# Will this change to a Trainium2 kernel pass its check?

The kernel runs 3 model parts in a row (jina, sd15, granite350) on the 8 cores of one Trainium2 chip. It is written with Tile and Bass and kept as a source tree under src/, which a build step joins into one file. The check builds it, runs it in the instruction-level simulator with the race detector on, and compares the outputs with a reference. The source before the change passes.

## The change

~~~diff
--- a/src/common/consts.py
+++ b/src/common/consts.py
@@ -10,17 +10,26 @@
     c.eye, c.ones = r.place("eye", [128, 128]), r.place("ones", [128, 128])
     c.ramp = r.place("ramp", [128, 128], F32)
     c.sign = r.place("sign", [128, 1], F32)
+    c.sign_row, c.own_row = r.place("sign_row", [1, 1], F32), r.place("own_row", [1, 4])
     c.eps = {e: r.place(f"eps{e}", [128, 1], F32) for e in (1e-05, 1e-06)}
     c.raw = [r.place(f"vec_raw{i}", [128, 128]) for i in range(2)]
     c.vec = [r.place(f"vec{i}", [128, 128], F32) for i in range(2)]
     return c
 def load_own(k):
-    sign = k.nc.inline_tensor(np.repeat(np.array([[1.0], [-1.0]], np.float32), 128, axis=1), name="sign_table")
-    slope = k.ins["jina_slope"][:].partition_broadcast(128)
+    c = k.const
+    sign = k.nc.inline_tensor(np.array([[1.0], [-1.0]], np.float32), name="sign_table")
     k.stream.load("load_own", [
-        (k.const.sign, k.const.sign[:], sign[bass.ds(k.parity, 1), :].rearrange("a p -> p a")),
-        (k.jina.slope_b, k.jina.slope_b[:], slope),
+        (c.sign_row, c.sign_row[:], sign[bass.ds(k.parity, 1), :]), (c.own_row, c.own_row[:, 0:3], k.ins["jina_slope"][:].unsqueeze(0)),
     ])
+def spread_own(k, bank):
+    c, slope = k.const, k.jina.slope
+    with Section(k, "own", c.sign_row, c.own_row, c.ones, c.sign, slope, bank) as s:
+        d = s.dve(k.dve.tensor_copy(out=c.own_row[:, 3:4], in_=c.sign_row[:]))
+        k.pe.wait_ge(s.DVE, d)
+        n = s.pe(k.pe.matmul(bank[:, 0:4], lhsT=c.ones[0:1, :], rhs=c.own_row[:], start=True, stop=True))
+        k.dve.wait_ge(s.PE, n)
+        s.dve(k.dve.tensor_scalar(out=slope[:], in0=bank[:, 0:3], scalar1=-1.0, scalar2=None, op0=ALU.mult))
+        s.dve(k.dve.tensor_copy(out=c.sign[:], in_=bank[:, 3:4]))
 def make(k):
     c = k.const
     with Section(k, "consts", *c.eps.values()) as s:
--- a/src/granite/load.py
+++ b/src/granite/load.py
@@ -8,8 +8,8 @@
     return w, w[:], k.ins[f"granite350_w_{name}"][:, :].rearrange(TILED, p=128)
 def past_keys(k, half, after):
     k.stream.load("g_load_keys", _past(k, "k", k.granite.past)[2 * half : 2 * half + 2], after=after)
-def past_values(k, after):
-    k.stream.load("g_load_values", _past(k, "v", k.granite.values), after=after)
+def past_values(k, first, last, after):
+    k.stream.load("g_load_values", _past(k, "v", k.granite.values)[first:last], after=after)
 def weights(k, names, after):
     t = k.granite
     tensors = {"q": t.wq, "k": t.wk, "v": t.wv, "o": t.wo, "gate": t.w_gate, "up": t.w_up, "down": t.w_down}
--- a/src/jina/attend.py
+++ b/src/jina/attend.py
@@ -12,9 +12,7 @@
         s.act(k.act.activation(out=t.gap[:, 1, :], in_=t.gap[:, 1, :], func=ACT.Abs, bias=k.const.sign[:]))
 def biases(k):
     t = k.jina
-    with Section(k, "j_bias", t.gap, t.slope, t.slope_b, *t.bias) as s:
-        d = s.dve(k.dve.tensor_scalar(out=t.slope[:], in0=t.slope_b[:], scalar1=-1.0, scalar2=None, op0=ALU.mult))
-        k.dve.wait_ge(s.DVE, d)
+    with Section(k, "j_bias", t.gap, t.slope, *t.bias) as s:
         for c in range(3):
             s.dve(k.dve.tensor_scalar(out=t.bias[c][:], in0=t.gap[:], scalar1=t.slope[:, c : c + 1], scalar2=None, op0=ALU.mult))
 def window(slot):
@@ -25,15 +23,17 @@
         for i, slot in enumerate(p.part.slots) for c in range(3)
     ]
 def scores(k, u, bank):
-    t, b = k.jina, u.b
+    t = k.jina
     rows = slice(64, 128) if u.c == 1 else slice(0, 64)
     q, key = (t.q_c, t.k_c) if u.c == 2 else (t.q_ab, t.k_ab)
-    both = lambda ap: ap.rearrange("p (a j) -> p a j", a=2)
-    with Section(k, "j_scores", q, key, t.bias[u.c], t.s[b], t.low[b]) as s:
+    with Section(k, "j_scores", q, key, bank) as s:
         for lo, hi in ((0, 512), (512, 768)):
             last = k.pe.matmul(bank[:, lo:hi], lhsT=q[rows, 128 * u.slot : 128 * u.slot + 128], rhs=key[rows, lo:hi], start=True, stop=True)
-        n = s.pe(last)
-        k.dve.wait_ge(s.PE, n)
+        s.pe(last)
+def weigh(k, u, bank):
+    t, b = k.jina, u.b
+    both = lambda ap: ap.rearrange("p (a j) -> p a j", a=2)
+    with Section(k, "j_weigh", t.bias[u.c], t.s[b], t.low[b]) as s:
         d = s.dve(k.dve.tensor_tensor_reduce(
             out=both(t.s[b][:]), in0=both(bank[:, 0:768]), in1=t.bias[u.c][:, :, window(u.slot)],
             scale=-1.0, scalar=3.0e38, op0=ALU.add, op1=ALU.min, accum_out=t.low[b][:],
@@ -42,14 +42,16 @@
         k.act.wait_ge(s.DVE, d)
         a = s.act(k.act.activation(out=t.p[b][:], in_=t.s[b][:], func=ACT.Exp, bias=t.low[b][:], scale=-1.0, accum_out=t.sum[b][:]))
         s.out(s.ACT, a, t.p[b], t.sum[b])
+def invert(k, u):
+    t, b, diag = k.jina, u.b, k.jina.diag[u.d]
+    with Section(k, "j_invert", t.sum[b], t.inv[b], diag, k.const.eye) as s:
+        d = s.dve(k.dve.reciprocal(out=t.inv[b][:], in_=t.sum[b][:]))
+        k.dve.wait_ge(s.DVE, d)
+        s.dve(k.dve.tensor_scalar(out=diag[:], in0=k.const.eye[:], scalar1=t.inv[b][:], scalar2=None, op0=ALU.mult))
 def turn(k, u):
     t, b, b4, b5, pt, diag = k.jina, u.b, k.ps.b4, k.ps.b5, k.jina.pt[u.d], k.jina.diag[u.d]
-    with Section(k, "j_turn", pt, t.sum[b], t.inv[b], k.const.eye) as s:
+    with Section(k, "j_turn", pt) as s:
         at = lambda j: slice(128 * j, 128 * j + 128)
-        d = s.dve(k.dve.reciprocal(out=t.inv[b][:], in_=t.sum[b][:]))
-        k.dve.wait_ge(s.DVE, d)
-        d = s.dve(k.dve.tensor_scalar(out=diag[:], in0=k.const.eye[:], scalar1=t.inv[b][:], scalar2=None, op0=ALU.mult))
-        k.pe.wait_ge(s.DVE, d)
         for j in range(4):
             last = mm.turn(k, b4[:, at(j)], t.p[b][:, at(j)], diag[:])
         n = s.pe(last)
--- a/src/jina/load.py
+++ b/src/jina/load.py
@@ -9,7 +9,10 @@
     x = k.ins["jina_x"][:, :].rearrange("(s p two) f -> two s p f", two=2, p=128)
     mine, other = (x[bass.ds(at, 1)][0] for at in (k.parity, k.sp.snap(1 - k.parity)))
     slots = [(t.x[i], t.x[i][:], (mine if i < 3 else other)[i % 3]) for i in range(6)]
-    k.stream.load("j_load_x", [*slots, _weight(k, t.wq, "q"), _weight(k, t.wv, "v")])
+    k.stream.load("j_load_x", slots)
+def others(k):
+    t = k.jina
+    k.stream.load("j_load_wqv", [_weight(k, t.wq, "q"), _weight(k, t.wv, "v")])
 def own(k):
     t, ins = k.jina, k.ins
     loads, at = [], 0
--- a/src/jina/plan.py
+++ b/src/jina/plan.py
@@ -26,7 +26,6 @@
     third = r.place("j_s2", [128, D], F32), r.place("j_p2", [128, D])
     r.used = after
     t.slope = r.place("j_slope", [128, 3], F32)
-    t.slope_b = r.place("j_slope_b", [128, 3])
     t.bias = [r.place(f"j_bias{c}", [128, 2, 640], F32) for c in range(3)]
     t.k_ab, t.k_c = r.place("j_k_ab", [128, D]), r.place("j_k_c", [64, D])
     t.q_ab, t.q_c = r.place("j_q_ab", [128, 384]), r.place("j_q_c", [64, 384])
--- a/src/jina/qkv.py
+++ b/src/jina/qkv.py
@@ -6,6 +6,10 @@
     t = k.jina
     with Section(k, "j_turn_x", *t.x, t.x_t, k.const.eye, k.ps.P0, k.ps.P1) as s:
         _turn(k, s)
+def keys(k):
+    t = k.jina
+    with Section(k, "j_keys", t.x_t, t.wk, k.ps.P0) as s:
+        s.pe(_features(k, k.ps.P0, t.wk, 0, 128, 768))
 def project(k):
     t, ps = k.jina, k.ps
     used = (t.x_t, t.wq, t.wk, t.wv, t.k_ab, t.k_c, t.q_ab, t.q_c, t.v, k.const.vec[0], ps.P0, ps.P1, ps.b4, ps.b5, ps.b6, ps.b7)
@@ -32,8 +36,6 @@
 def _project(k, s):
     t, ps = k.jina, k.ps
     col = lambda name, i, rows: vectors.column(k, name, i, rows)
-    n = s.pe(_features(k, ps.P0, t.wk, 0, 128, 768))
-    k.dve.wait_ge(s.PE, n)
     s.dve(k.dve.tensor_scalar(out=t.k_ab[:], in0=ps.P0[:, 0:768], scalar1=col("jina_b_k", 0, 128), scalar2=None, op0=ALU.add))
     n = s.pe(_features(k, ps.b4, t.wq, 0, 128, 384))
     k.dve.wait_ge(s.PE, n)
--- a/src/schedule.py
+++ b/src/schedule.py
@@ -41,7 +41,7 @@
     warm(k, pair, 3, 512)
 def _begin(k):
     name = lambda layer: [n for n, _ in layer]
-    t = k.jina
+    t, ps = k.jina, k.ps
     j_load.keys(k)
     consts.make(k)
     k.dve.memset(k.sd15.wcq[:, :, 640:688], 0.0)
@@ -52,128 +52,133 @@
     k.parity = k.sp.snap(k.pid & 1)
     j_load.positions(k)
     consts.load_own(k)
+    j_load.others(k)
     vectors.load(k, name(jina.VECTORS)[:3], "act")
     ffn.table(k, ffn.LOGS)
-    warm(k, k.ps.b7, 10)
+    warm(k, ps.b7, 10)
     vectors.load(k, name(jina.VECTORS)[3:], "sp")
+    j_qkv.turn(k)
+    j_qkv.keys(k)
+    consts.spread_own(k, ps.b6)
     j_attend.gaps(k)
-    j_qkv.turn(k)
-    vectors.make(k, 0, k.ps.b7)
+    vectors.make(k, 0, ps.b7)
     vectors.load(k, name(sd15.VECTORS + granite.VECTORS), "act")
     j_load.own(k)
     s_load.memory(k)
     s_load.own(k, None)
     s_load.cross(k, None)
     g_keys.shift_table(k)
+    j_qkv.project(k)
     j_attend.biases(k)
-    j_qkv.project(k)
     g_load.past_keys(k, 0, None)
-    g_load.past_keys(k, 1, None)
 def _jina(k):
     t, ps = k.jina, k.ps
     crit, rest = t.crit, t.rest
-    a, b, c = j_attend.scores, j_attend.turn, j_attend.mix
+    s, x, r, b, c = (lambda i, *bank, f=f: f(k, u[i], *bank) for f in (j_attend.scores, j_attend.weigh, j_attend.invert, j_attend.turn, j_attend.mix))
     u = j_attend.units(crit, 0) + j_attend.units(rest, 3)
-    a(k, u[0], ps.P0), a(k, u[1], ps.P1), warm(k, ps.b6, 3), a(k, u[2], ps.P0), warm(k, ps.b6, 2)
-    b(k, u[0]), warm(k, ps.b6, 1), c(k, u[0]), b(k, u[1]), warm(k, ps.b6, 1), c(k, u[1]), b(k, u[2]), warm(k, ps.b6, 1), c(k, u[2])
+    s(0, ps.P0), s(1, ps.P1), x(0, ps.P0), x(1, ps.P1), s(2, ps.P0), r(0), r(1), b(0), x(2, ps.P0)
+    c(0), b(1), r(2), c(1), b(2), c(2)
     exchange.scatter(k, crit.mix_in[:], crit.mix[:])
     j_mixer.own_rows(k)
-    s_memory.make(k)
-    a(k, u[3], ps.P0), warm(k, ps.P1, 4, 512)
+    s(3, ps.P0), x(3, ps.P0), warm(k, ps.P1, 4, 512)
     j_mixer.project(k, crit)
     _norm(k, j_mixer.job(k, crit, "a"), ps.P1)
     exchange.gather(k, crit.all[:], crit.x1_b[:].rearrange(FLAT))
-    exchange.gather(k, k.sd15.cross[:], k.sd15.pack[:], "side")
     ffn.table(k, ffn.TANH)
     j_mixer.add_bias(k, crit)
-    a(k, u[4], ps.P0), a(k, u[5], ps.P1), b(k, u[3]), c(k, u[3]), b(k, u[4]), c(k, u[4]), a(k, u[6], ps.P0)
+    r(3), b(3), s(4, ps.P0), x(4, ps.P0), c(3), s(5, ps.P1), x(5, ps.P1), s(6, ps.P0), x(6, ps.P0)
     s_load.feed(k, crit.all)
+    g_load.past_keys(k, 1, None)
     banks = (ps.P1[:, 0:512], 0), (ps.P1[:, 512:1024], 1), (ps.b6[:], 2)
     ffn.whole(k, j_mixer.net(k, crit), (ps.P1, ps.b6), banks)
     ffn.table(k, ffn.LOGS)
     exchange.scatter(k, crit.sums[:], crit.all[:])
-    b(k, u[5]), a(k, u[7], ps.P0), c(k, u[5]), b(k, u[6]), c(k, u[6])
+    r(4), r(5), b(4), c(4), b(5), r(6), c(5), b(6), c(6)
     vectors.make(k, 1, ps.b4)
     j_mixer.total(k, crit)
     _norm(k, j_mixer.job(k, crit, "m"), ps.P1)
 def _sd15(k):
     t, ps, rest, crit = k.sd15, k.ps, k.jina.rest, k.jina.crit
     every, sums = t.all[:, :, 0:160], t.sums[:, :, 0:160]
-    a, b, c, u = j_attend.scores, j_attend.turn, j_attend.mix, j_attend.units(rest, 3)
+    u = j_attend.units(rest, 3)[4:]
+    s, x, r, b, c = (lambda i, *bank, f=f: f(k, u[i - 7], *bank) for f in (j_attend.scores, j_attend.weigh, j_attend.invert, j_attend.turn, j_attend.mix))
     net = j_mixer.net(k, rest)
     _norm(k, s_own.first_job(k, crit.y_t), ps.P1)
     exchange.gather(k, every, t.h[:].rearrange(FLAT))
-    b(k, u[4]), c(k, u[4]), a(k, u[5], ps.P0)
+    s(7, ps.P0), x(7, ps.P0), s(8, ps.P0), x(8, ps.P0), r(7), b(7), c(7)
     s_own.residual(k, crit.y_t)
-    rows_out.turn(k, crit.y_t, crit.y, 6, 32, ps.P0)
-    rows_out.send(k, "j_crit", crit.y, 32, 768, k.outs[0][0:256, :])
     s_own.scores(k)
-    b(k, u[5]), c(k, u[5])
+    g_load.weights(k, "q", t.qk)
+    r(8), b(8), c(8)
     exchange.scatter(k, rest.mix_in[:], rest.mix[:], "side")
-    g_load.weights(k, "qkv", t.qk)
     s_own.values(k)
     exchange.scatter(k, sums, every)
+    s_memory.make(k)
+    exchange.gather(k, k.sd15.cross[:], k.sd15.pack[:], "side")
+    rows_out.turn(k, crit.y_t, crit.y, 6, 32, ps.P0)
     j_mixer.project(k, rest)
-    norm.layer(k, j_mixer.job(k, rest, "a"))
-    exchange.gather(k, rest.all[:], rest.x1_b[:].rearrange(FLAT), "side")
-    g_load.weights(k, "o", t.sums)
+    g_load.weights(k, "kvo", t.sums)
     s_cross.total(k)
     _norm(k, s_cross.job(k, "c"), ps.P1)
-    ffn.table(k, ffn.TANH)
+    norm.center(k, j_mixer.job(k, rest, "a"))
     s_cross.add_bias(k, "sd15_b_co")
     s_cross.scores(k)
-    ffn.part_gate(k, net, 0)
+    norm.finish(k, j_mixer.job(k, rest, "a"))
+    exchange.gather(k, rest.all[:], rest.x1_b[:].rearrange(FLAT), "side")
     s_cross.values(k)
-    ffn.part_up(k, net, 0)
-    ffn.table(k, ffn.LOGS)
     s_cross.project(k)
     g_keys.rotation(k)
     _norm(k, s_cross.job(k, "m"), ps.P1)
     exchange.gather(k, every, t.h[:].rearrange(FLAT))
+    rows_out.send(k, "j_crit", crit.y, 32, 768, k.outs[0][0:256, :])
     ffn.table(k, ffn.TANH)
     s_cross.add_bias(k, "sd15_b_down")
     j_mixer.add_bias(k, rest)
-    ffn.part_gate(k, net, 1), ffn.part_up(k, net, 1)
-    g_load.past_values(k, t.all)
+    ffn.part_gate(k, net, 0), ffn.part_up(k, net, 0)
+    g_load.past_values(k, 0, 3, t.all)
     ffn.whole(k, s_feed.net(k), (ps.P1, ps.b6, ps.b7), ((ps.b7[:], 0), (ps.P1[:, 0:512], 0), (ps.P1[:, 512:1024], 1)))
     exchange.scatter(k, sums, every)
-    ffn.part_gate(k, net, 2), ffn.part_up(k, net, 2)
-    ffn.table(k, ffn.LOGS)
-    g_keys.turn(k, 0)
+    ffn.part_gate(k, net, 1), ffn.part_up(k, net, 1)
+    g_load.past_values(k, 3, 4, t.sums)
+    g_load.weights(k, ("gate", "up", "down"), None)
     s_feed.total(k)
 def _granite(k):
     t, ps, rest, crit = k.granite, k.ps, k.jina.rest, k.jina.crit
     every, sums = t.all[:, :, 0:128], t.sums[:, :, 0:128]
     net = j_mixer.net(k, rest)
     g_project.start(k, k.sd15.y_t)
+    ffn.table(k, ffn.LOGS)
     norm.rms(k, g_project.job(k, "a"))
-    g_keys.turn(k, 1), g_keys.turn(k, 2)
-    g_load.weights(k, ("gate", "up", "down"), k.sd15.y_t)
-    rows_out.turn(k, k.sd15.y_t, k.sd15.y, 5, 32, ps.P0)
-    rows_out.send(k, "s", k.sd15.y, 32, 640, k.outs[1][:, :])
+    for i in range(3):
+        g_keys.turn(k, i)
     g_project.project(k)
     for i in range(3, 8):
         g_keys.turn(k, i)
+    ffn.table(k, ffn.TANH)
     g_attend.scores(k)
-    warm(k, ps.P0, 4)
+    ffn.part_gate(k, net, 2)
     g_attend.weights(k)
-    warm(k, ps.P0, 2)
+    ffn.part_up(k, net, 2)
     g_attend.values(k)
-    for m in range(6):
-        ffn.part_down(k, net, m)
-    exchange.scatter(k, rest.sums[:], rest.all[:], "side")
+    rows_out.turn(k, k.sd15.y_t, k.sd15.y, 5, 32, ps.P0)
+    rows_out.send(k, "s", k.sd15.y, 32, 640, k.outs[1][:, :])
+    ffn.table(k, ffn.LOGS)
     g_feed.out_project(k)
     norm.rms(k, g_project.job(k, "m"))
     exchange.gather(k, every, t.h[:].rearrange(FLAT))
     ffn.table(k, ffn.TANH)
+    for m in range(6):
+        ffn.part_down(k, net, m)
     ffn.whole(k, g_feed.net(k), (ps.P1, ps.b6, ps.b7), ((ps.b6[:], 0), (ps.b7[:], 0)))
     exchange.scatter(k, sums, every)
+    exchange.scatter(k, rest.sums[:], rest.all[:], "side")
     ffn.table(k, ffn.LOGS)
+    warm(k, ps.P1, 5)
+    g_feed.total(k)
+    rows_out.turn(k, t.y_t, t.y, 8, 16, ps.P1)
+    rows_out.send(k, "g", t.y, 16, 1024, k.outs[2][:, :], parity=False, stream=None)
     j_mixer.total(k, rest)
     norm.layer(k, j_mixer.job(k, rest, "m"))
     rows_out.turn(k, rest.y_t, rest.y, 6, 64, ps.P0)
-    g_feed.total(k)
-    rows_out.turn(k, t.y_t, t.y, 8, 16, ps.P0)
-    rows_out.send(k, "g", t.y, 16, 1024, k.outs[2][:, :], parity=False, stream=None)
     rows_out.send(k, "j_rest", rest.y, 64, 768, k.outs[0][256:768, :])
 
~~~

## Review

The diff removes j_slope_b from src/jina/plan.py and leaves j_bias and j_k_ab placed after it. That shifts every later offset in the region. This read of the plan asks where those tiles are placed, what r.used is reset to, and which other tiles share the bytes.

~~~text
$ cat -n src/jina/plan.py | sed -n '1,75p'
1	from types import SimpleNamespace
2	from src.common.arena import F32
3	from src.jina.config import CRIT, D, HIDDEN, REST, TILES
4	def place(arena):
5	    t = SimpleNamespace(crit=SimpleNamespace(part=CRIT), rest=SimpleNamespace(part=REST))
6	    _attention(t, arena.region("jina_attn"))
7	    w = arena.region("jina_weights")
8	    t.wo_ab, t.wo_c = (w.place(f"j_wo_{x}", [128, 4, D]) for x in ("ab", "c"))
9	    t.w_gate, t.w_up = (w.place(f"j_w_{x}", [128, TILES, HIDDEN]) for x in ("gate", "up"))
10	    t.w_down = w.place("j_w_down", [128, HIDDEN // 128, D])
11	    r = arena.region("jina_rows")
12	    for p in (t.crit, t.rest):
13	        _rows(p, r)
14	        _feed(p, r)
15	    t.xo = r.place("j_xo", [96, D])
16	    t.xo_t = r.place("j_xo_t", [128, TILES, 96], F32)
17	    t.y_s = r.place("s_y", [32, 640])
18	    return t
19	def _attention(t, r):
20	    t.x = [r.place(f"j_x{i}", [128, D]) for i in range(6)]
21	    t.x_t = r.place("j_x_t", [128, TILES, D])
22	    t.wq, t.wk, t.wv = (r.place(f"j_w{x}", [128, TILES, 192]) for x in "qkv")
23	    at = r.used
24	    t.gap = r.place("j_gap", [128, 2, 640], F32)
25	    after, r.used = r.used, at
26	    third = r.place("j_s2", [128, D], F32), r.place("j_p2", [128, D])
27	    r.used = after
28	    t.slope = r.place("j_slope", [128, 3], F32)
29	    t.slope_b = r.place("j_slope_b", [128, 3])
30	    t.bias = [r.place(f"j_bias{c}", [128, 2, 640], F32) for c in range(3)]
31	    t.k_ab, t.k_c = r.place("j_k_ab", [128, D]), r.place("j_k_c", [64, D])
32	    t.q_ab, t.q_c = r.place("j_q_ab", [128, 384]), r.place("j_q_c", [64, 384])
33	    t.v = r.place("j_v", [128, 6, 192])
34	    t.s = [*(r.place(f"j_s{i}", [128, D], F32) for i in range(2)), third[0]]
35	    t.p = [*(r.place(f"j_p{i}", [128, D]) for i in range(2)), third[1]]
36	    t.pt = [r.place(f"j_pt{i}", [128, D]) for i in range(2)]
37	    t.diag = [r.place(f"j_diag{i}", [128, 128]) for i in range(2)]
38	    t.low, t.sum, t.inv = ([r.place(f"j_{x}{i}", [128, 1], F32) for i in range(3)] for x in ("low", "sum", "inv"))
39	def _rows(p, r):
40	    n, rows = p.part.name, p.part.rows
41	    p.mix = r.place(f"j_mix_{n}", [128, 8, rows])
42	    p.mix_in = r.place(f"j_mix_in_{n}", [128, 8, rows])
43	    p.x1 = r.place(f"j_x1_{n}", [128, TILES, rows], F32)
44	    p.x1_b = r.place(f"j_x1_b_{n}", [128, TILES, rows])
45	    p.all = r.place(f"j_all_{n}", [128, 8, TILES * rows])
46	    p.sums = r.place(f"j_sums_{n}", [128, 8, TILES * rows])
47	    p.y_t = r.place(f"j_y_t_{n}", [128, TILES, rows])
48	    p.y = r.place(f"j_y_{n}", [rows, D])
49	    p.z, p.c, p.w = (r.place(f"j_{x}_{n}", [128, TILES, rows], F32) for x in "zcw")
50	    p.z_b, p.q = (r.place(f"j_{x}_{n}", [128, TILES, rows]) for x in ("z_b", "q"))
51	    p.r = r.place(f"j_r_{n}", [128, 2, rows], F32)
52	def _feed(p, r):
53	    n, rows = p.part.name, p.part.count
54	    p.scratch = r.used
55	    p.big = [[r.place(f"j_f{i}{j}_{n}", [128, rows], F32) for i in range(3)] for j in range(2 if rows == 256 else 1)]
56	    p.hid = [r.place(f"j_hid{m}_{n}", [128, rows]) for m in range(3)]
~~~

The plan shows j_s2 and j_p2 lying on j_gap (4608 of 5120 bytes), with j_slope_b in front of three biases. Which tiles share by region is not shown there. The plan names src.common.arena; this read asks how place, region and rounding decide offsets, and how overlays by region are set.

~~~text
$ cat -n src/common/arena.py | sed -n '1,75p'
1	from types import SimpleNamespace
2	from concourse import mybir
3	F32, BF16 = mybir.dt.float32, mybir.dt.bfloat16
4	SIZE = 212768
5	BANK = 512
6	KB = 1024
7	MAP = {
8	    "const": (0, 6),
9	    "jina_weights": (6, 27),
10	    "granite_feed": (6, 12),
11	    "jina_rows": (33, 60),
12	    "jina_attn": (93, 66),
13	    "sd15_rows": (93, 6.25),
14	    "granite_past": (99.25, 16),
15	    "granite_wq": (119, 16),
16	    "granite_wo": (135, 16),
17	    "granite_wkv": (151, 8),
18	    "sd15_weights": (159, 31),
19	    "granite_values": (159, 16),
20	    "granite_rows": (176, 13),
21	    "granite_rotation": (206, 1.75),
22	    "granite_keys": (190, 16),
23	    "sd15_memory": (190, 6),
24	}
25	class Region:
26	    def __init__(self, arena, start, size):
27	        self.arena, self.start, self.size, self.used = arena, start, size, 0
28	    def place(self, name, shape, dtype=BF16):
29	        nbytes = 4 if dtype == F32 else 2
30	        for n in shape[1:]:
31	            nbytes *= n
32	        at = self.used
33	        self.used = -(-(at + nbytes) // 32) * 32
34	        assert self.used <= self.size, f"{name}: {self.used} bytes, the region has {self.size}"
35	        return self.arena.nc.alloc_sbuf_tensor_at(name, list(shape), dtype, offset=self.arena.base + self.start + at)
36	class Arena:
37	    def __init__(self, nc):
38	        self.nc = nc
39	        self.base = -(-nc.sbuf_base // 32) * 32
40	        nc.alloc_sbuf_tensor("arena", [128, SIZE], mybir.dt.uint8)
41	        self.ps = SimpleNamespace()
42	        for i in range(2):
43	            setattr(self.ps, f"P{i}", nc.alloc_psum_tensor(f"P{i}", [128, 2 * BANK], F32))
44	        for i in range(4, 8):
45	            setattr(self.ps, f"b{i}", nc.alloc_psum_tensor(f"b{i}", [128, BANK], F32))
46	        self.consts = self.region("const")
47	    def region(self, name, skip=0):
48	        start, size = (int(n * KB) for n in MAP[name])
49	        assert start + size <= SIZE, name
50	        return Region(self, start + skip, size - skip)
~~~

Arena places by byte: jina_attn covers 93 to 159 KB and granite_past, granite_wq, granite_wo and granite_wkv lie inside it, so early weight loads may hit j_p2, the biases or j_p. The diff loads q ahead of r(8) and b(8). Which buffer does unit 8 use, and which waits do weigh, invert, turn and mix hold?

~~~text
$ cat -n src/jina/attend.py | sed -n '1,80p'
1	from types import SimpleNamespace
2	from concourse import mybir
3	from src.common import mm, vectors
4	from src.common.section import Section
5	ACT, ALU = mybir.ActivationFunctionType, mybir.AluOpType
6	def gaps(k):
7	    t = k.jina
8	    with Section(k, "j_gaps", t.gap, k.const.sign) as s:
9	        n = s.pool(k.pool.iota(t.gap[:], [[0, 2], [2, 640]], base=-512, channel_multiplier=-2, allow_small_or_imprecise_dtypes=True))
10	        k.act.wait_ge(s.POOL, n)
11	        s.act(k.act.activation(out=t.gap[:, 0, :], in_=t.gap[:, 0, :], func=ACT.Abs))
12	        s.act(k.act.activation(out=t.gap[:, 1, :], in_=t.gap[:, 1, :], func=ACT.Abs, bias=k.const.sign[:]))
13	def biases(k):
14	    t = k.jina
15	    with Section(k, "j_bias", t.gap, t.slope, t.slope_b, *t.bias) as s:
16	        d = s.dve(k.dve.tensor_scalar(out=t.slope[:], in0=t.slope_b[:], scalar1=-1.0, scalar2=None, op0=ALU.mult))
17	        k.dve.wait_ge(s.DVE, d)
18	        for c in range(3):
19	            s.dve(k.dve.tensor_scalar(out=t.bias[c][:], in0=t.gap[:], scalar1=t.slope[:, c : c + 1], scalar2=None, op0=ALU.mult))
20	def window(slot):
21	    return slice(256 - 128 * slot, 640 - 128 * slot)
22	def units(p, first):
23	    return [
24	        SimpleNamespace(p=p, i=i, slot=slot, c=c, b=(first + 3 * i + c) % 3, d=(first + 3 * i + c) % 2)
25	        for i, slot in enumerate(p.part.slots) for c in range(3)
26	    ]
27	def scores(k, u, bank):
28	    t, b = k.jina, u.b
29	    rows = slice(64, 128) if u.c == 1 else slice(0, 64)
30	    q, key = (t.q_c, t.k_c) if u.c == 2 else (t.q_ab, t.k_ab)
31	    both = lambda ap: ap.rearrange("p (a j) -> p a j", a=2)
32	    with Section(k, "j_scores", q, key, t.bias[u.c], t.s[b], t.low[b]) as s:
33	        for lo, hi in ((0, 512), (512, 768)):
34	            last = k.pe.matmul(bank[:, lo:hi], lhsT=q[rows, 128 * u.slot : 128 * u.slot + 128], rhs=key[rows, lo:hi], start=True, stop=True)
35	        n = s.pe(last)
36	        k.dve.wait_ge(s.PE, n)
37	        d = s.dve(k.dve.tensor_tensor_reduce(
38	            out=both(t.s[b][:]), in0=both(bank[:, 0:768]), in1=t.bias[u.c][:, :, window(u.slot)],
39	            scale=-1.0, scalar=3.0e38, op0=ALU.add, op1=ALU.min, accum_out=t.low[b][:],
40	        ))
41	        s.out(s.DVE, d, bank)
42	        k.act.wait_ge(s.DVE, d)
43	        a = s.act(k.act.activation(out=t.p[b][:], in_=t.s[b][:], func=ACT.Exp, bias=t.low[b][:], scale=-1.0, accum_out=t.sum[b][:]))
44	        s.out(s.ACT, a, t.p[b], t.sum[b])
45	def turn(k, u):
46	    t, b, b4, b5, pt, diag = k.jina, u.b, k.ps.b4, k.ps.b5, k.jina.pt[u.d], k.jina.diag[u.d]
47	    with Section(k, "j_turn", pt, t.sum[b], t.inv[b], k.const.eye) as s:
48	        at = lambda j: slice(128 * j, 128 * j + 128)
49	        d = s.dve(k.dve.reciprocal(out=t.inv[b][:], in_=t.sum[b][:]))
50	        k.dve.wait_ge(s.DVE, d)
51	        d = s.dve(k.dve.tensor_scalar(out=diag[:], in0=k.const.eye[:], scalar1=t.inv[b][:], scalar2=None, op0=ALU.mult))
52	        k.pe.wait_ge(s.DVE, d)
53	        for j in range(4):
54	            last = mm.turn(k, b4[:, at(j)], t.p[b][:, at(j)], diag[:])
55	        n = s.pe(last)
56	        k.act.wait_ge(s.PE, n)
57	        a = s.act(k.act.copy(out=pt[:, 0:512], in_=b4[:]))
58	        for j in range(2):
59	            last = mm.turn(k, b5[:, at(j)], t.p[b][:, at(4 + j)], diag[:])
60	        n = s.pe(last)
61	        s.out(s.PE, n, t.p[b], diag)
62	        k.dve.wait_ge(s.PE, n)
63	        d = s.dve(k.dve.tensor_copy(out=pt[:, 512:768], in_=b5[:, 0:256]))
64	        s.out(s.ACT, a, b4)
65	        s.out(s.DVE, d, b5)
66	def mix(k, u):
67	    t, p, pt, half = k.jina, u.p, k.jina.pt[u.d], u.p.part.half
68	    bank = k.ps.b5 if u.c == 2 else k.ps.b7
69	    rows = slice(64, 128) if u.c == 1 else slice(0, 64)
70	    out = bank[0:64, 384:512] if u.c == 2 else bank[rows, 0:128]
71	    with Section(k, "j_mix", t.v, bank, *([k.const.vec[0], p.mix] if u.c else [])) as s:
72	        n = s.pe(mm.acc(k, out, ((t.v[:, j, 64 * u.c : 64 * u.c + 64], pt[:, 128 * j : 128 * j + 128]) for j in range(6))))
73	        s.out(s.PE, n, pt)
74	        if u.c == 0:
75	            return
76	        blocks = 128 // half
77	        dst = p.mix[:, blocks * u.i : blocks * (u.i + 1), :]
78	        split = lambda ap: ap.rearrange("p (s i) -> p s i", i=half)
79	        if u.c == 1:
80	            k.act.wait_ge(s.PE, n)
~~~

Unit 8 uses j_p2, which lies inside granite_wq, by (3 + 3*1 + 2) % 3 = 2. The waits that Tile adds are not visible: weigh reads a bank that its Section call does not name but s.out lists at a DVE count (line 41), and s.pe(last) now ends scores with no DVE wait. How does Section treat listed tiles, unlisted tiles and out?

~~~text
$ cat -n src/common/section.py | sed -n '1,80p'
1	class Section:
2	    def __init__(self, k, name, *used):
3	        self.used, self.ended, self.done, self.total = used, [], {}, {}
4	        self.PE, self.ACT, self.DVE, self.POOL = k.sems
5	        self._body = k.tc.tile_critical(name=name, done=self.done)
6	    def __enter__(self):
7	        self._body.__enter__()
8	        return self
9	    def __exit__(self, kind, *rest):
10	        if kind is None:
11	            for sem, n in self.total.items():
12	                self.done.setdefault((sem, n), []).extend(t[:] for t in self.used)
13	        return self._body.__exit__(kind, *rest)
14	    def out(self, sem, count, *tensors):
15	        self.done.setdefault((sem, count), []).extend(t[:] for t in tensors)
16	    def _count(self, sem, inst):
17	        inst.then_inc(sem, 1)
18	        self.total[sem] = self.total.get(sem, 0) + 1
19	        return self.total[sem]
20	    def pe(self, inst):
21	        return self._count(self.PE, inst)
22	    def act(self, inst):
23	        return self._count(self.ACT, inst)
24	    def dve(self, inst):
25	        return self._count(self.DVE, inst)
26	    def pool(self, inst):
27	        return self._count(self.POOL, inst)
~~~

Section wraps tile_critical and gives it a done map: listed tiles end at every semaphore's total, out tiles at one count. What tile_critical waits for on entry, and whether it tracks a tile outside the list, is not shown. Where does the library define it?

~~~text
$ grep -rnE 'tile_critical|critical_done|done\b.*dict|def .*critical' lib/concourse
(library or docs, not printed)
~~~

The grep placed tile_critical in lib/concourse/tile_rust.pyi. This read asks what a body with done waits for on entry, and whether a tile outside the list is tracked.

~~~text
$ cat -n lib/concourse/tile_rust.pyi | sed -n '843,922p'
(library or docs, not printed)
~~~

Those lines gave only the signature: done maps a semaphore and a count to a list of access patterns, and the waiting rule was not shown. The docs may state it. Which waits does a tile_critical with done take on entry and for later readers, and what happens to accesses that the list omits?

~~~text
$ grep -rnE 'done=|done map|in `?done|`done`' docs
(library or docs, not printed)
~~~

The grep pointed to docs/trainium-docs/programming-models/02-tile.md, lines 118 to 160, where done is specified and where omitted tensors placed with alloc_sbuf_tensor_at are treated specially. This read asks what an omitted tile and an early end count mean for waits within a section and between sections.

~~~text
$ cat -n docs/trainium-docs/programming-models/02-tile.md | sed -n '116,166p'
(library or docs, not printed)
~~~

The guide showed that, with done=, body instructions wait for earlier work on their tensors, that listed tiles end at their counts, and that alloc_sbuf_tensor_at tiles with different names on shared bytes are aliases. So the q load ahead of turn(8) is the main hazard: does stream.load, the call behind g_load.weights, place the DMA there or defer it?

~~~text
$ cat -n src/common/stream.py | sed -n '1,60p'
1	class Stream:
2	    def __init__(self, k):
3	        self.k = k
4	        self.rings = {"sp": [k.tc.alloc_semaphore(f"load_sp{i}") for i in range(10)], "act": [k.tc.alloc_semaphore(f"load_act{i}") for i in range(6)]}
5	        self.turn = {"sp": 0, "act": 0}
6	    def load(self, name, loads, queue="sp", after=None):
7	        ring, done, total, own = self.rings[queue], {}, {}, {}
8	        engine = {"sp": self.k.sp, "act": self.k.act}[queue]
9	        if after is not None:
10	            engine.keepalive_nop([engine.lower_ap(after[:])])
11	        with self.k.tc.tile_critical(name=name, done=done):
12	            for tensor, dst, src in loads:
13	                if tensor.name not in own:
14	                    own[tensor.name] = ring[self.turn[queue] % len(ring)], tensor
15	                    self.turn[queue] += 1
16	                    sem = own[tensor.name][0]
17	                    if sem in total:
18	                        engine.wait_ge(sem, total[sem])
19	                sem = own[tensor.name][0]
20	                engine.dma_start(out=dst, in_=src).then_inc(sem, 16)
21	                total[sem] = total.get(sem, 0) + 16
22	            last = {}
23	            for sem, tensor in own.values():
24	                last.setdefault(sem, []).append(tensor)
25	            for sem, tensors in last.items():
26	                done[(sem, total[sem])] = [t[:] for t in tensors]
~~~

Stream.load writes the DMA at the place of the call, in a tile_critical that lists each destination, so Stream itself does not defer the q load. MAP gives granite_wq 119 to 135 KB; its placed tile is not yet shown. Which tile lies in each region, how wide is it, and what else is placed in const?

~~~text
$ grep -rnE 'region\(|\.place\(.*(g_w|granite|g_past|g_val|wq|s_qk|vec|stat)|consts\.place|memset\(.*ones' src
src/schedule.py:27:    k.const = consts.place(k.arena)
src/common/arena.py:46:        self.consts = self.region("const")
src/common/arena.py:47:    def region(self, name, skip=0):
src/common/consts.py:14:    c.raw = [r.place(f"vec_raw{i}", [128, 128]) for i in range(2)]
src/common/consts.py:15:    c.vec = [r.place(f"vec{i}", [128, 128], F32) for i in range(2)]
src/common/consts.py:27:        d = s.dve(k.dve.memset(c.ones[:], 1.0))
src/jina/plan.py:6:    _attention(t, arena.region("jina_attn"))
src/jina/plan.py:7:    w = arena.region("jina_weights")
src/jina/plan.py:11:    r = arena.region("jina_rows")
src/sd15/plan.py:6:    w = arena.region("sd15_weights")
src/sd15/plan.py:13:    m = arena.region("sd15_memory")
src/sd15/plan.py:17:    t.cross = arena.consts.place("s_cross", [128, 8, MEM + WIDTH])
src/sd15/plan.py:18:    _rows(t, arena.region("sd15_rows"))
src/sd15/plan.py:19:    _attention(t, arena.region("jina_rows", jina.crit.scratch))
src/sd15/plan.py:22:    t.qk, t.v_t = r.place("s_qk", [WIDTH, 2 * KEYS]), r.place("s_v_t", [WIDTH, KEYS])
src/granite/plan.py:6:    t.wq = arena.region("granite_wq").place("g_wq", [128, TILES, D])
src/granite/plan.py:7:    w = arena.region("granite_wkv")
src/granite/plan.py:8:    t.wk, t.wv = (w.place(f"g_w{x}", [128, TILES, 256]) for x in "kv")
src/granite/plan.py:9:    f = arena.region("granite_feed")
src/granite/plan.py:10:    t.w_gate, t.w_up = (f.place(f"g_w_{x}", [128, TILES, 256]) for x in ("gate", "up"))
src/granite/plan.py:11:    t.w_down = f.place("g_w_down", [128, 2, D])
src/granite/plan.py:12:    past, keys, values = (arena.region(f"granite_{x}") for x in ("past", "keys", "values"))
src/granite/plan.py:17:    t.wo = arena.region("granite_wo").place("g_wo", [128, TILES, D])
src/granite/plan.py:18:    r = arena.region("granite_rotation")
src/granite/plan.py:21:    _rows(t, arena.region("granite_rows"))
~~~

The regions hold g_wq [128, TILES, D] alone at 119 KB, and consts.py line 27 sets ones to 1.0. Widths depend on D and TILES, and the diff calls norm.center and norm.finish, unseen so far. What are D, TILES and the rest slots, do those functions exist, and how does weights iterate its names?

~~~text
$ grep -rnE '^[A-Z, ]*(D|TILES|REST|CRIT)[A-Z, ]* = |def (center|finish|layer|turn|_part|weights|acc)\b|slots=|for n(ame)? in names|_weight\(k, n|mm\.turn\(k, b' src
src/common/mm.py:1:def acc(k, out, pairs):
src/common/mm.py:6:def turn(k, out, src, eye):
src/common/norm.py:9:def center(k, j):
src/common/norm.py:28:def finish(k, j):
src/common/norm.py:38:def layer(k, j):
src/common/rows_out.py:4:def turn(k, y_t, y, tiles, rows, bank):
src/common/rows_out.py:7:            last = mm.turn(k, bank[0:rows, 128 * m : 128 * m + 128], y_t[:, m, :], k.const.eye[:])
src/common/vectors.py:3:REPEATED = ("granite350_cos", "granite350_sin")
src/common/vectors.py:15:    for name in names:
src/common/vectors.py:30:        n = s.pe(mm.turn(k, bank[:, 0:128], c.raw[tile][:], c.eye[:]))
src/jina/config.py:2:D, TILES, HIDDEN, HEAD = 768, 6, 384, 64
src/jina/config.py:4:SHARDS = {
src/jina/config.py:21:CRIT = Part("crit", 0, 256, (0,))
src/jina/config.py:22:REST = Part("rest", 256, 512, (1, 2))
src/jina/mixer.py:13:            last = mm.turn(k, bank[:, 128 * m : 128 * m + 96], t.xo[:, 128 * m : 128 * m + 128], eye[0:96, 0:96])
src/jina/attend.py:45:def turn(k, u):
src/jina/attend.py:54:            last = mm.turn(k, b4[:, at(j)], t.p[b][:, at(j)], diag[:])
src/jina/attend.py:59:            last = mm.turn(k, b5[:, at(j)], t.p[b][:, at(4 + j)], diag[:])
src/jina/load.py:2:TILED = "(t p) c -> p t c"
src/jina/qkv.py:5:def turn(k):
src/jina/qkv.py:21:            last = mm.turn(k, bank[:, 128 * f : 128 * f + 128], t.x[i][:, 128 * f : 128 * f + 128], k.const.eye[:])
src/sd15/config.py:2:D, TILES, HEADS, WIDTH, ROWS, KEYS, MEM = 640, 5, 8, 80, 32, 256, 128
src/sd15/config.py:4:SHARDS = {
src/sd15/own.py:52:                last = mm.turn(k, bank[:, 128 * g : 128 * g + 128], t.p[:, g, 128 * i : 128 * i + 128], t.diag[g][:])
src/sd15/load.py:1:TILED = "(t p) c -> p t c"
src/build.py:155:LOADED = {}
src/granite/config.py:2:D, TILES, B, KV, GROUP, HEADS, HEAD, PAST, PAIRS = 1024, 8, 16, 4, 4, 16, 64, 256, 64
src/granite/config.py:3:EPS, SCALE, RESIDUAL = 1e-06, 0.0625, 0.263
src/granite/config.py:4:SHARDS = {
src/granite/attend.py:34:def weights(k):
src/granite/load.py:2:TILED = "(t p) c -> p t c"
src/granite/load.py:13:def weights(k, names, after):
src/granite/keys.py:6:def turn(k, i):
src/granite/keys.py:14:                last = mm.turn(k, bank[:, 128 * j : 128 * j + 128], past[:, first + j, :], eye[:])
~~~

REST has slots (1, 2), Jina D is 768, Granite D and TILES are 1024 and 8, and center and finish exist in norm.py; how weights iterates its names was not shown. With j_p2 inside g_wq by bytes, does the simulator or the build report a read through a placement whose bytes another tensor took?

~~~text
$ grep -rnE '(another|other) tensor.{0,60}(bytes|memory|overw|wrote|written)|stale (read|data|alias)|uninit.{0,40}read|(overwritten|clobber).{0,40}alias|alias.{0,50}(overwritten|clobber|stale)' docs
(library or docs, not printed)
~~~

The docs lines did not show whether the simulator or the build reports an overtaken placement, so detection stays likely. The deciding bytes are settled: j_p2 lies inside g_wq, and the q load stands between weigh(8) and turn(8). Does the check on the changed kernel report that turn reads bytes that belong to g_wq?

## Verdict

1. The change splits scores, weigh and invert, moves the Jina biases, and loads g_wq right after s_own.scores, ahead of r(8), b(8), c(8). Before, the "qkv" load followed b and c of that unit.
2. Unit 8 is rest slot index 1, c=2: b=(3+3+2)%3=2 (attend.py 24), so weigh writes j_p2 and turn reads it (attend.py 54, 59).
3. Bytes in jina_attn: j_x 6*1536=9216, j_x_t 9216, three weights of 2304, so j_gap and j_s2 begin at 25344. With j_s2 at 3072 bytes, j_p2 holds 28416 to 29952. g_wq begins at (119-93)*1024=26624 and is 8*1024*2=16384 bytes long, to 43008. It covers j_p2.
4. Stream.load issues the DMA in place (stream.py 20). With done=, Tile treats aliases at the edges of a section as it treats overlapping uses of one tensor (guide 154), so the DMA should wait for weigh(8), and turn(8) for the DMA. A race is unlikely, but the probabilities are gone, and turn reads g_wq bytes as j_p2.
5. Closed: bank, j_s, j_p and j_diag reuse follows listed tiles and aliases (guide 151 to 154); ones is 1.0 (consts.py 27); dropping j_slope_b does not move j_p2.
6. Open: the room left in const, the norm.center and norm.finish banks, the order of collectives, and detection, which the docs grep did not show. Step 4 weighs most: a bad read, likely reported as such.

Forecast: bad read.

## The check

~~~text
tile_stack_jina_sd15_granite350.py: 35 modules, 1460 lines
E   concourse.bass_interp.WorkerFailure: Worker process crashed during simulation: 1 (exit code 1), 2 (exit code 1), 3 (exit code 1), 4 (exit code 1), 5 (exit code 1), 6 (exit code 1), 7 (exit code 1), 8 (exit code 1)
E   Worker 1 raised RuntimeError: Attempt to read data for sbuf tensor timed_kernel/j_p2_118 (id: 31) accessed memory that's potentially conflicting with
E     - timed_kernel/g_wq_233 (debug: Some(OpDebugInfo(OpDebugInfoData { op_name: None, tensorizer_id: None, filename: Some("tile_stack_jina_sd15_granite350.py"), lineno: Some(38), bass_funcname: Some("common_arena__Region.place"), kernel_name: Some("test_tile_stack_jina_sd15_granite350:timed_kernel"), 
E    [len(self.mem_ids) = 189]
E   caused by RuntimeError: in instruction I-1429: OpDebugInfo(OpDebugInfoData { op_name: None, tensorizer_id: None, filename: Some("tile_stack_jina_sd15_granite350.py"), lineno: Some(196), bass_funcname: Some("common_mm__turn"), kernel_name: Some("test_tile_stack_jina_sd15_granite350:timed_kernel"), 
E   (The other workers' errors are in this exception's `raised`, and on stderr.)
1 failed
~~~

## Finding the cause

The run answered the question: worker 1 stopped when mm.turn read j_p2 in bytes that conflict with g_wq. This read looks at _sd15 in the changed schedule: where do the q load and unit 8's calls stand, and which load or exchange stands next to them?

~~~text
$ cat -n src/schedule.py | sed -n '73,142p'
73	    g_load.past_keys(k, 0, None)
74	def _jina(k):
75	    t, ps = k.jina, k.ps
76	    crit, rest = t.crit, t.rest
77	    s, x, r, b, c = (lambda i, *bank, f=f: f(k, u[i], *bank) for f in (j_attend.scores, j_attend.weigh, j_attend.invert, j_attend.turn, j_attend.mix))
78	    u = j_attend.units(crit, 0) + j_attend.units(rest, 3)
79	    s(0, ps.P0), s(1, ps.P1), x(0, ps.P0), x(1, ps.P1), s(2, ps.P0), r(0), r(1), b(0), x(2, ps.P0)
80	    c(0), b(1), r(2), c(1), b(2), c(2)
81	    exchange.scatter(k, crit.mix_in[:], crit.mix[:])
82	    j_mixer.own_rows(k)
83	    s(3, ps.P0), x(3, ps.P0), warm(k, ps.P1, 4, 512)
84	    j_mixer.project(k, crit)
85	    _norm(k, j_mixer.job(k, crit, "a"), ps.P1)
86	    exchange.gather(k, crit.all[:], crit.x1_b[:].rearrange(FLAT))
87	    ffn.table(k, ffn.TANH)
88	    j_mixer.add_bias(k, crit)
89	    r(3), b(3), s(4, ps.P0), x(4, ps.P0), c(3), s(5, ps.P1), x(5, ps.P1), s(6, ps.P0), x(6, ps.P0)
90	    s_load.feed(k, crit.all)
91	    g_load.past_keys(k, 1, None)
92	    banks = (ps.P1[:, 0:512], 0), (ps.P1[:, 512:1024], 1), (ps.b6[:], 2)
93	    ffn.whole(k, j_mixer.net(k, crit), (ps.P1, ps.b6), banks)
94	    ffn.table(k, ffn.LOGS)
95	    exchange.scatter(k, crit.sums[:], crit.all[:])
96	    r(4), r(5), b(4), c(4), b(5), r(6), c(5), b(6), c(6)
97	    vectors.make(k, 1, ps.b4)
98	    j_mixer.total(k, crit)
99	    _norm(k, j_mixer.job(k, crit, "m"), ps.P1)
100	def _sd15(k):
101	    t, ps, rest, crit = k.sd15, k.ps, k.jina.rest, k.jina.crit
102	    every, sums = t.all[:, :, 0:160], t.sums[:, :, 0:160]
103	    u = j_attend.units(rest, 3)[4:]
104	    s, x, r, b, c = (lambda i, *bank, f=f: f(k, u[i - 7], *bank) for f in (j_attend.scores, j_attend.weigh, j_attend.invert, j_attend.turn, j_attend.mix))
105	    net = j_mixer.net(k, rest)
106	    _norm(k, s_own.first_job(k, crit.y_t), ps.P1)
107	    exchange.gather(k, every, t.h[:].rearrange(FLAT))
108	    s(7, ps.P0), x(7, ps.P0), s(8, ps.P0), x(8, ps.P0), r(7), b(7), c(7)
109	    s_own.residual(k, crit.y_t)
110	    s_own.scores(k)
111	    g_load.weights(k, "q", t.qk)
112	    r(8), b(8), c(8)
113	    exchange.scatter(k, rest.mix_in[:], rest.mix[:], "side")
114	    s_own.values(k)
115	    exchange.scatter(k, sums, every)
116	    s_memory.make(k)
117	    exchange.gather(k, k.sd15.cross[:], k.sd15.pack[:], "side")
118	    rows_out.turn(k, crit.y_t, crit.y, 6, 32, ps.P0)
119	    j_mixer.project(k, rest)
120	    g_load.weights(k, "kvo", t.sums)
121	    s_cross.total(k)
122	    _norm(k, s_cross.job(k, "c"), ps.P1)
123	    norm.center(k, j_mixer.job(k, rest, "a"))
124	    s_cross.add_bias(k, "sd15_b_co")
125	    s_cross.scores(k)
126	    norm.finish(k, j_mixer.job(k, rest, "a"))
127	    exchange.gather(k, rest.all[:], rest.x1_b[:].rearrange(FLAT), "side")
128	    s_cross.values(k)
129	    s_cross.project(k)
130	    g_keys.rotation(k)
131	    _norm(k, s_cross.job(k, "m"), ps.P1)
132	    exchange.gather(k, every, t.h[:].rearrange(FLAT))
133	    rows_out.send(k, "j_crit", crit.y, 32, 768, k.outs[0][0:256, :])
134	    ffn.table(k, ffn.TANH)
135	    s_cross.add_bias(k, "sd15_b_down")
136	    j_mixer.add_bias(k, rest)
137	    ffn.part_gate(k, net, 0), ffn.part_up(k, net, 0)
138	    g_load.past_values(k, 0, 3, t.all)
139	    ffn.whole(k, s_feed.net(k), (ps.P1, ps.b6, ps.b7), ((ps.b7[:], 0), (ps.P1[:, 0:512], 0), (ps.P1[:, 512:1024], 1)))
140	    exchange.scatter(k, sums, every)
141	    ffn.part_gate(k, net, 1), ffn.part_up(k, net, 1)
142	    g_load.past_values(k, 3, 4, t.sums)
~~~

The read answered the question: line 111 of src/schedule.py loads q after s_own.scores, and line 112 runs r(8), b(8) and c(8) after it, with the side scatter at line 113. Does the check pass once the load stands behind line 112, with the rest of the change kept?

The message names j_p2, read in common_mm__turn, in bytes conflicting with g_wq. The region map puts g_wq at 119 KB, which is 26624 bytes into jina_attn, for 16384 bytes; j_p2 holds 28416 to 29952 there. Line 108 of src/schedule.py runs x(8), whose exponential fills j_p2, since unit 8 has b = 8 % 3 = 2. Line 111, moved ahead by the change, then loads g_wq over it. Line 112 runs b(8), and turn reads j_p2 through the placement that the load has overtaken. A wait of turn for the load would not bring back the old values. The trigger is the move of g_load.weights(k, "q", t.qk) ahead of r(8), b(8), c(8).

~~~diff
--- a/src/schedule.py
+++ b/src/schedule.py
@@ -108,8 +108,8 @@
     s(7, ps.P0), x(7, ps.P0), s(8, ps.P0), x(8, ps.P0), r(7), b(7), c(7)
     s_own.residual(k, crit.y_t)
     s_own.scores(k)
+    r(8), b(8), c(8)
     g_load.weights(k, "q", t.qk)
-    r(8), b(8), c(8)
     exchange.scatter(k, rest.mix_in[:], rest.mix[:], "side")
     s_own.values(k)
     exchange.scatter(k, sums, every)
~~~

The q load will wait for the last read of j_p2 in turn(8), so the j_p2 error should be gone. The check will likely pass; the banks of norm.center and norm.finish and the order of collectives were not read and remain the open risk.

~~~text
tile_stack_jina_sd15_granite350.py: 35 modules, 1460 lines
Relative error of output 0 in the simulator: 3.980e-03
Relative error of output 1 in the simulator: 7.099e-03
Relative error of output 2 in the simulator: 7.398e-03
1 passed
~~~

The fix was run again with one part left out at a time (lines of the changed kernel):
- src/schedule.py:111: needed; without it: E   AssertionError: relative error 2.005783e-01 > 2e-2 in output 0
- src/schedule.py:112: needed; without it: E   concourse.bass_interp.WorkerFailure: Worker process crashed during simulation: 2 (exit code 1), 4 (exit code 1), 5 (exit code 1), 6 (exit code 1), 7 (exit code 1), 8 (exit code 1)

## Why

In src/schedule.py the change placed g_load.weights(k, "q", t.qk) after x(8), which fills j_p2, and before b(8), whose turn reads j_p2. j_p2 holds bytes 28416 to 29952 of jina_attn, inside g_wq, which spans 26624 to 43008. The load overwrote j_p2 before turn read it, and worker 1 stopped on a j_p2 read "potentially conflicting with" g_wq. The patch only put r(8), b(8), c(8) ahead of that load, and the check passed.

Across these versions, with j_p2 inside g_wq, the q load stood after the last unit's turn and mix in the source before the change and in the version that passed; the version that failed had it between that unit's weigh and its turn.

Read before the verdict: src/jina/plan.py:1-75, src/common/arena.py:1-75, src/jina/attend.py:1-80, src/common/section.py:1-80, lib/concourse/tile_rust.pyi:843-922, docs/trainium-docs/programming-models/02-tile.md:116-166, src/common/stream.py:1-60.
